# Will this change to a Trainium2 kernel pass its check?

The kernel runs 3 model parts in a row (ditxl, bertb, codegen350) on the 8 cores of one Trainium2 chip. It is written with Tile and Bass and kept as a source tree under src/, which a build step joins into one file. The check builds it, runs it in the instruction-level simulator with the race detector on, and compares the outputs with a reference. The source before the change passes.

## The change

~~~diff
--- a/src/ditxl/up.py
+++ b/src/ditxl/up.py
@@ -20,13 +20,14 @@
     t, s, act, n = k.t, k.s, k.act, c.CHUNKS[m]
     act.wait_ge(s.up_pe, 5 * u + m + 1)
     act.activation(t.d_hid[:n, m, :], k.bank(bank)[:n, :384], ACT.Gelu_apprx_tanh, bias=t.d_cols[:n, c.B_UP + m : c.B_UP + m + 1]).then_inc(s.up_act, 1)
-def late(k, m, bank):
+def late(k, m, bank, first=0, last_chunk=c.KC):
     t, s, pe, n = k.t, k.s, k.pe, c.CHUNKS[m]
     if m == 0:
         for p in range(c.PIECES):
             pe.wait_ge(getattr(s, f"x_h2_1{p}"), exchange.RECV)
         k.act.wait_ge(s.dn_pe, 9)
-    for j in range(c.KC):
+    for j in range(first, last_chunk):
         last = pe.matmul(k.bank(bank)[:n, :384], t.d_wup[:, j, 128 * m : 128 * m + n], t.d_h2a1[:, :, j, :], start=j == 0, stop=j == c.KC - 1)
-    last.then_inc(s.up_pe, 1)
+    if last_chunk == c.KC:
+        last.then_inc(s.up_pe, 1)
 
--- a/src/schedule.py
+++ b/src/schedule.py
@@ -60,20 +60,20 @@
     keys.turns(k, 0, (0, 4, 5))
     keys.turned(k, k.pe, 3)
     boproj.project(k)
-    up.late(k, 4, 2)
+    up.late(k, 4, 2, 0, 4)
     boproj.ln_start(k)
+    up.late(k, 4, 2, 4)
+    boproj.ln_end(k)
     k.pe.wait_ge(k.s.up_act, 8)
-    keys.turns(k, 3, (3,))
-    boproj.ln_end(k)
+    warm(k, 3, 3)
+    rot.ranks(k), rot.masks(k)
     k.act.preload_act_table(ACT.Gelu_apprx_tanh)
     up.gelu(k, 1, 3, 1), up.gelu(k, 1, 4, 2)
-    keys.turned(k, k.pe, 4)
     ff.up(k), ff.residual(k)
     k.act.preload_act_table_set("natural_log_exp_and_others")
-    keys.turns(k, 4, (6, 7))
+    keys.turns(k, 3, (6, 7))
     ff.down(k)
-    rot.ranks(k), rot.masks(k)
-    keys.turned(k, k.pe, 6)
+    keys.turned(k, k.pe, 5)
     ff.ln_start(k)
     down.down(k, 1, 0, 2)
     ff.ln_end(k)
@@ -84,13 +84,13 @@
     rot.rotation(k, 5)
     k.pe.wait_ge(k.s.bd_act, 5)
     k.pe.wait_ge(k.s.ro_act, 1)
-    keys.turns(k, 6, (6, 7, 0))
+    keys.turns(k, 5, (6, 7, 0))
     k.pe.wait_ge(k.s.ro_act, 2)
-    keys.turns(k, 9, (4,))
+    keys.turns(k, 8, (4,))
     k.pe.wait_ge(k.s.cr_dve, rot.COLUMNS)
-    keys.turns(k, 10, (5,))
-    keys.turned(k, k.pe, 9)
-    keys.turns(k, 11, (6,))
+    keys.turns(k, 9, (5,))
+    keys.turned(k, k.pe, 7)
+    keys.turns(k, 10, (6, 7))
     keys.turned(k, k.pe, 12)
     down.residual(k, 1)
 def codegen350(k):
--- a/src/stream_order.py
+++ b/src/stream_order.py
@@ -12,13 +12,13 @@
     g.rows(k)
     g.keys(k, 2)
     wait(s.x_mix0, RECV)
-    b.up(k, 0)
+    b.up(k, 0), b.up(k, 1)
     wait(s.at_pv, 2)
     wait(s.x_h2_02, RECV)
-    b.up(k, 1)
+    b.up(k, 2)
     wait(s.x_hand1, RECV)
     wait(s.op_pe, 10)
-    b.up(k, 2), b.up(k, 3), g.keys(k, 3), b.down(k, 0), g.keys(k, 0)
+    b.up(k, 3), g.keys(k, 3), b.down(k, 0), g.keys(k, 0)
     wait(s.x_bmix, RECV)
     b.down(k, 1), b.down(k, 2)
     wait(s.rd_pe, 3)
@@ -27,9 +27,8 @@
     g.qkv(k)
     wait(s.up_pe, 10)
     g.keys(k, 1)
-    wait(s.bu_pe, 3)
+    wait(s.x_hand_c, RECV)
     g.ff(k)
-    wait(s.x_hand_c, RECV)
     wait(s.bd_pe, 2)
     for i in range(4):
         g.values(k, i)
~~~

## Review

The diff reorders tensor-engine work in src/schedule.py and shifts the arguments of keys.turns and keys.turned. This read opens src/schedule.py from the top. What runs before and after the changed hunks in lines 1-80, and where do rot.ranks and rot.masks stand?

~~~text
$ cat -n src/schedule.py | sed -n '1,80p'
1	from concourse import mybir
2	from src.bertb import ff, qkv as bqkv
3	from src.bertb import heads as bheads
4	from src.bertb import oproj as boproj
5	from src.bertb import out as bout
6	from src.codegen350 import ff as cff
7	from src.codegen350 import keys, rot, scores
8	from src.codegen350 import qkv as cqkv
9	from src import stream_order as stream
10	from src.codegen350.load import COUNTS
11	from src.plan import FIRST, LOADED, SECOND, SUM
12	from src.common import exchange, setup
13	from src.common.warm import warm
14	from src.ditxl import columns, down, heads, ln1, load, mod, oproj, out, own, qkv, up
15	BF, ACT = mybir.dt.bfloat16, mybir.ActivationFunctionType
16	def first_vectors(k):
17	    mod.silu(k)
18	    load.short_rows(k)
19	    columns.first_biases(k, 6)
20	    mod.first(k, 7)
21	    load.late_rows(k)
22	def start(k):
23	    k.act.preload_act_table_set("exp_and_others")
24	    setup.constants(k)
25	    load.early(k)
26	    qkv.fixed(k)
27	    mod.cond(k, 7)
28	    k.act.preload_act_table_set("natural_log_exp_and_others")
29	    ln1.ln1(k, lambda: first_vectors(k), lambda: mod.first_total(k, 7))
30	    mod.apply_first(k)
31	def ditxl(k):
32	    heads.run(k)
33	    oproj.send_mix(k)
34	    mod.second_total(k, 4)
35	    own.own_rows(k, 4)
36	    bqkv.columns(k, 4)
37	    oproj.project(k, 0), oproj.ln2_start(k, 0), oproj.ln2_end(k, 0), oproj.send_h2(k, 0)
38	    oproj.project(k, 1)
39	    up.up(k, 0)
40	    oproj.ln2_start(k, 1)
41	    up.up(k, 1)
42	    oproj.ln2_end(k, 1), oproj.send_h2(k, 1)
43	    k.act.preload_act_table(ACT.Gelu_apprx_tanh)
44	    up.up(k, 2)
45	    bqkv.fixed(k)
46	    down.residual(k, 0)
47	    down.down(k, 0, 0, 6)
48	    down.down(k, 0, 6, 9)
49	    down.total(k, 0, 0), bqkv.hand_over(k, 0)
50	    down.total(k, 0, 1), bqkv.hand_over(k, 1)
51	    for m in range(3):
52	        up.late(k, m, m + 1), up.gelu(k, 1, m, m + 1)
53	    k.act.preload_act_table_set("natural_log_exp_and_others")
54	def bertb(k):
55	    bqkv.products(k), bqkv.empty(k)
56	    bheads.run(k, lambda: (down.total(k, 0, 2), boproj.residual(k)))
57	    boproj.send_mix(k, 8)
58	    up.late(k, 3, 1)
59	    k.pe.wait_ge(k.s.at_mix, 8)
60	    keys.turns(k, 0, (0, 4, 5))
61	    keys.turned(k, k.pe, 3)
62	    boproj.project(k)
63	    up.late(k, 4, 2)
64	    boproj.ln_start(k)
65	    k.pe.wait_ge(k.s.up_act, 8)
66	    keys.turns(k, 3, (3,))
67	    boproj.ln_end(k)
68	    k.act.preload_act_table(ACT.Gelu_apprx_tanh)
69	    up.gelu(k, 1, 3, 1), up.gelu(k, 1, 4, 2)
70	    keys.turned(k, k.pe, 4)
71	    ff.up(k), ff.residual(k)
72	    k.act.preload_act_table_set("natural_log_exp_and_others")
73	    keys.turns(k, 4, (6, 7))
74	    ff.down(k)
75	    rot.ranks(k), rot.masks(k)
76	    keys.turned(k, k.pe, 6)
77	    ff.ln_start(k)
78	    down.down(k, 1, 0, 2)
79	    ff.ln_end(k)
80	    cqkv.hand_over(k)
~~~

The lines show rot.ranks and rot.masks at line 75, after ff.down, and the old keys.turns(k, 3, (3,)) at line 66; the body of warm is not shown. This grep follows keys.turns, keys.turned, warm, ranks and masks from the diff. Where are they defined and called in src/?

~~~text
$ grep -rnE 'def (turns|turned|warm|ranks|masks|rotation|boproj|ln_start|ln_end|turn|scores)\b|warm\(|turned\(|turns\(|kt_(pe|dve|act)|COLUMNS|cr_dve' src
src/ditxl/qkv.py:43:def turn(k, h):
src/ditxl/ln1.py:11:def turn(k, j):
src/ditxl/ln1.py:36:        warm(k, 6, 2)
src/schedule.py:60:    keys.turns(k, 0, (0, 4, 5))
src/schedule.py:61:    keys.turned(k, k.pe, 3)
src/schedule.py:66:    keys.turns(k, 3, (3,))
src/schedule.py:70:    keys.turned(k, k.pe, 4)
src/schedule.py:73:    keys.turns(k, 4, (6, 7))
src/schedule.py:76:    keys.turned(k, k.pe, 6)
src/schedule.py:87:    keys.turns(k, 6, (6, 7, 0))
src/schedule.py:89:    keys.turns(k, 9, (4,))
src/schedule.py:90:    k.pe.wait_ge(k.s.cr_dve, rot.COLUMNS)
src/schedule.py:91:    keys.turns(k, 10, (5,))
src/schedule.py:92:    keys.turned(k, k.pe, 9)
src/schedule.py:93:    keys.turns(k, 11, (6,))
src/schedule.py:94:    keys.turned(k, k.pe, 12)
src/schedule.py:100:    k.pe.wait_ge(k.s.cr_dve, rot.ROT)
src/common/warm.py:1:def warm(k, bank, n):
src/common/sems.py:12:    "rows_c cr_pe cr_dve ck_pe ck_act ck_dve x_hand_c cl_pe cl_dve cl_act cq_pe cq_dve cq_act cs_pe cs_dve cs_act cf_pe cf_act cf_dve x_part x_out"
src/bertb/ff.py:58:def ln_start(k):
src/bertb/ff.py:61:def ln_end(k):
src/bertb/oproj.py:39:def ln_start(k):
src/bertb/oproj.py:42:def ln_end(k):
src/codegen350/scores.py:7:def scores(k):
src/codegen350/rot.py:3:def ranks(k):
src/codegen350/rot.py:7:        dve.memset(t.c_first[:], one).then_inc(s.cr_dve, 1)
src/codegen350/rot.py:8:        dve.memset(t.c_fr[:], one).then_inc(s.cr_dve, 1)
src/codegen350/rot.py:9:def masks(k):
src/codegen350/rot.py:15:        dve.memset(out, value).then_inc(s.cr_dve, 1)
src/codegen350/rot.py:16:def rotation(k, bank):
src/codegen350/rot.py:19:    dve.wait_ge(s.cr_dve, 11)
src/codegen350/rot.py:23:            dve.tensor_copy(t.c_row[:, 0, at], t.c_cs[:, 0, :]).then_inc(s.cr_dve, 1)
src/codegen350/rot.py:24:            dve.tensor_scalar(t.c_row[:, 1, at], t.c_cs[:, 1, :], -1.0 if odd else 1.0, None, ALU.mult).then_inc(s.cr_dve, 1)
src/codegen350/rot.py:25:    pe.wait_ge(s.cr_dve, 19)
src/codegen350/rot.py:32:    dve.tensor_copy(t.c_csc[:], ps).then_inc(s.cr_dve, 1)
src/codegen350/rot.py:33:    dve.tensor_copy(t.c_swap[:, :, 0], pairs[:, :, 1]).then_inc(s.cr_dve, 1)
src/codegen350/rot.py:34:    dve.tensor_copy(t.c_swap[:, :, 1], pairs[:, :, 0]).then_inc(s.cr_dve, 1)
src/codegen350/rot.py:35:    dve.wait_ge(s.cr_dve, 22)
src/codegen350/rot.py:36:    dve.tensor_scalar(t.c_swap[:], t.c_swap[:], t.c_csc[:, 1:2], None, ALU.mult).then_inc(s.cr_dve, 1)
src/codegen350/rot.py:37:    dve.wait_ge(s.cr_dve, 23)
(49 lines in all)
~~~

The lines of src/schedule.py stop at 80, while the last hunk of the diff changes later turns. In src/schedule.py the diff's codegen350 calls are made through keys and rot, imported at line 7. What do rot.ranks and rot.masks wait on, read and write, and which banks do they take?

~~~text
$ cat -n src/codegen350/rot.py | sed -n '1,75p'
1	from src.common.kernel import ALU
2	from src.codegen350 import config as c
3	def ranks(k):
4	    t, s, dve = k.t, k.s, k.dve
5	    for arm in dve.switch_core_id(n=128):
6	        one = 1.0 if arm.logical % 8 == 0 else 0.0
7	        dve.memset(t.c_first[:], one).then_inc(s.cr_dve, 1)
8	        dve.memset(t.c_fr[:], one).then_inc(s.cr_dve, 1)
9	def masks(k):
10	    t, s, dve = k.t, k.s, k.dve
11	    for out, value in (
12	        (t.c_rot4[:], 0.0), (t.c_row[:, 0, :], 1.0), (t.c_row[:, 1, :], 0.0), (t.c_one[:], 1.0), (t.c_hrow[:, 0, 0:64], 1.0), (t.c_hrow[:, 1, 64:128], 1.0),
13	        (t.c_hrow[:, 0, 64:128], 0.0), (t.c_hrow[:, 1, 0:64], 0.0), (t.c_p[:], 0.0),
14	    ):
15	        dve.memset(out, value).then_inc(s.cr_dve, 1)
16	def rotation(k, bank):
17	    t, s, dve, pe = k.t, k.s, k.dve, k.pe
18	    dve.wait_ge(s.rows_c, 48)
19	    dve.wait_ge(s.cr_dve, 11)
20	    for h in range(2):
21	        for odd in range(2):
22	            at = slice(64 * h + odd, 64 * h + 32, 2)
23	            dve.tensor_copy(t.c_row[:, 0, at], t.c_cs[:, 0, :]).then_inc(s.cr_dve, 1)
24	            dve.tensor_scalar(t.c_row[:, 1, at], t.c_cs[:, 1, :], -1.0 if odd else 1.0, None, ALU.mult).then_inc(s.cr_dve, 1)
25	    pe.wait_ge(s.cr_dve, 19)
26	    ps = k.bank(bank)[:, 0:2]
27	    for i in range(2):
28	        last = pe.matmul(ps[:, i : i + 1], t.c_row[:, i, :], t.c_one[:], start=True, stop=True)
29	    last.then_inc(s.cr_pe, 1)
30	    pairs = t.ident[:].rearrange("p (a two) -> p a two", two=2)
31	    dve.wait_ge(s.cr_pe, 1)
32	    dve.tensor_copy(t.c_csc[:], ps).then_inc(s.cr_dve, 1)
33	    dve.tensor_copy(t.c_swap[:, :, 0], pairs[:, :, 1]).then_inc(s.cr_dve, 1)
34	    dve.tensor_copy(t.c_swap[:, :, 1], pairs[:, :, 0]).then_inc(s.cr_dve, 1)
35	    dve.wait_ge(s.cr_dve, 22)
36	    dve.tensor_scalar(t.c_swap[:], t.c_swap[:], t.c_csc[:, 1:2], None, ALU.mult).then_inc(s.cr_dve, 1)
37	    dve.wait_ge(s.cr_dve, 23)
38	    swapped = t.c_swap[:].rearrange("p a two -> p (a two)")
39	    dve.scalar_tensor_tensor(t.c_rot[:], t.ident[:], t.c_csc[:, 0:1], swapped, ALU.mult, ALU.add).then_inc(s.cr_dve, 1)
40	    dve.wait_ge(s.cr_dve, 24)
41	    for i in range(4):
42	        h, r = i // 2, i % 2
43	        dve.tensor_copy(t.c_rot4[:, i, 64 * r : 64 * r + 64], t.c_rot[:, 64 * h : 64 * h + 64]).then_inc(s.cr_dve, 1)
44	COLUMNS, ROT = 20, 28
~~~

The diff renumbers the arguments of keys.turns and keys.turned, imported from src/codegen350 at line 7 of src/schedule.py. How does the first argument of turns choose a wait count, and what does turned wait for?

~~~text
$ cat -n src/codegen350/keys.py | sed -n '1,70p'
1	from src.common.kernel import BF
2	from src.common.stream import RING
3	from src.codegen350 import config as c
4	GROUPS = c.B // c.GROUP
5	def tile(k, b):
6	    t = k.t
7	    return (t.c_k0, t.c_k1, t.c_k2, t.c_k3)[b // c.PIECE], b % c.PIECE
8	def key_t(k, b):
9	    v, i = tile(k, b)
10	    return v[:, i, :]
11	ORDER = (6, 7, 8, 9, 10, 11, 0, 1, 2, 3, 4, 5)
12	def turn(k, r, bank):
13	    s, pe, engine = k.s, k.pe, (k.act, k.dve)[r % 2]
14	    first = c.GROUP * ORDER[r]
15	    v, i = tile(k, first)
16	    if i == 0:
17	        n = c.KEYS[first // c.PIECE]
18	        pe.wait_ge(k.ring[n % RING], 16 * (n // RING + 1))
19	    ps = k.bank(bank, dt=BF)
20	    for b in range(c.GROUP):
21	        last = pe.transpose(ps[:, 128 * b : 128 * b + 128], v[:, i + b, :], k.t.ident[:])
22	    last.then_inc(s.ck_pe, 1)
23	    engine.wait_ge(s.ck_pe, r + 1)
24	    out, src = v[:, i : i + c.GROUP, :], ps.rearrange("p (b n) -> p b n", n=128)
25	    if engine is k.act:
26	        engine.copy(out, src).then_inc(s.ck_act, 1)
27	    else:
28	        engine.tensor_copy(out, src).then_inc(s.ck_dve, 1)
29	def turns(k, first, banks):
30	    for i, bank in enumerate(banks):
31	        turn(k, first + i, bank)
32	def turned(k, engine, n):
33	    engine.wait_ge(k.s.ck_act, (n + 1) // 2)
34	    engine.wait_ge(k.s.ck_dve, n // 2)
~~~

rot.masks (lines 9-15) sets c_rot4, c_row, c_one, c_hrow and c_p to 0.0 or 1.0 on the vector engine with no wait, so moving it ahead of ff.up may overwrite another tile's bytes; turn (lines 12-28 of keys.py) alternates ACT and DVE by r, and turned makes an engine wait for the copies of the first n turns. Following c_rot4, where does src/codegen350/plan.py place these tiles?

~~~text
$ cat -n src/codegen350/plan.py | sed -n '1,75p'
1	from concourse import mybir
2	from src.common.arena import run
3	from src.codegen350.config import B, D, E, KC, PIECE, XC
4	BF, F32 = mybir.dt.bfloat16, mybir.dt.float32
5	CACHE = [128, PIECE, 128]
6	def consts(at):
7	    f, z = "load", "cout"
8	    return run(
9	        at,
10	        ("c_rot", [128, 128], BF, f, z), ("c_rot4", [128, 4, 128], BF, f, z), ("c_swap", [128, 64, 2], BF, f, z), ("c_row", [1, 2, 128], F32, f, z), ("c_cs", [1, 2, 16], BF, f, z),
11	        ("c_one", [1, 1], F32, f, z), ("c_csc", [128, 2], F32, f, z), ("c_hrow", [1, 2, 128], BF, f, z),
12	        ("c_first", [128, 1], F32, f, z), ("c_fr", [1, B], BF, f, z), ("c_bdn", [1, D], BF, f, z),
13	    )
14	def key(at, i, first):
15	    return run(at, (f"c_k{i}", CACHE, BF, first, "cattn"))
16	def received(at):
17	    return run(at, ("c_ya", [128, 8, XC, 48], BF, "boproj", "cqkv"))
18	def values(at, *pieces):
19	    return run(at, *((f"c_v{i}", CACHE, BF, "bout", "cattn") for i in pieces))
20	def wo(at):
21	    return run(at, ("c_wo", [128, 2, D], BF, "bout", "cout"))
22	def wqkv(at):
23	    return run(at, ("c_wqkv", [128, 3, KC, 128], BF, "bup", "cqkv"))
24	def weights(at):
25	    return run(at, ("c_wup", [128, KC, 512], BF, "bdn", "cattn"), ("c_wdn", [128, 4, D], BF, "bdn", "cout"))
26	def acts(at):
27	    f, x, h = "bdn", [128, XC, B], [128, B]
28	    return run(
29	        at,
30	        ("c_x", x, BF, "bout", "cout"), ("c_c", x, BF, "cqkv", "cqkv"), ("c_sq", x, BF, "cqkv", "cqkv"), ("c_rstd", h, F32, "cqkv", "cqkv"),
31	        ("c_t", x, BF, "cqkv", "cqkv"), ("c_hT", [128, KC, B], BF, "cqkv", "cattn"),
32	        ("c_q", h, BF, "cqkv", "cattn"), ("c_k", h, BF, "cqkv", "cattn"), ("c_v", [64, 2, B], BF, "cqkv", "cattn"), ("c_qbd", [128, 4, B], BF, "cqkv", "cattn"),
33	        ("c_z", [64, 2, B], BF, "cqkv", "cattn"), ("c_sb", [128, 2, B], BF, "cattn", "cattn"), ("c_nm", [B, 2], F32, "cattn", "cattn"),
34	        ("c_nmax", [B, 2], BF, "cattn", "cattn"), ("c_mrow", [1, 2, B], BF, "cattn", "cattn"), ("c_p", [128, 4, B], BF, f, "cattn"),
35	        ("c_ps", [128, 2, B], F32, "cattn", "cattn"), ("c_dd", [128, 2, B], F32, "cattn", "cattn"), ("c_u", [64, 2, B], F32, "cattn", "cattn"), ("c_mix", [128, 2, B], BF, "cattn", "cout"),
36	        ("c_hid", [128, 4, B], BF, "cattn", "cout"), ("c_xm", x, BF, "cqkv", "cout"), ("c_part", [B, D], BF, "cout", "cout"),
37	        ("c_pr", [B, 8, 128], BF, "cqkv", "cout"), ("c_blk", [B, 128], BF, "cout", "cout"), ("c_y", [B, 8, 128], BF, "cqkv", "cout"),
38	    )
~~~

The memory of c_rot4, c_row, c_one, c_hrow and c_p decides whether the earlier memsets are safe, and src/schedule.py imports FIRST, LOADED, SECOND and SUM from src/plan.py at line 11. Which bases and which live tiles does src/plan.py give, and how are codegen350 tiles joined to those of bertb?

~~~text
$ cat -n src/plan.py | sed -n '1,80p'
1	from concourse import mybir
2	from src.common.arena import BASE, END, run
3	from src.bertb import plan as b
4	from src.codegen350 import plan as c
5	from src.ditxl import plan as d
6	BF, F32 = mybir.dt.bfloat16, mybir.dt.float32
7	f, z = "load", "cout"
8	CONST, at = run(
9	    0,
10	    ("ident", [128, 128], BF, f, z), ("ones", [128, 128], BF, f, z), ("ident_f", [128, 128], F32, f, z), ("eps6", [128, 1], F32, f, z), ("eps5", [128, 1], F32, f, z),
11	)
12	D_COLS, at = d.columns(at)
13	B_COLS, at = b.columns(at)
14	C_CONSTS, EARLY_AT = c.consts(at)
15	EARLY, MIDDLE_AT = d.early(EARLY_AT)
16	D_FF, b_ff_at = d.ff(EARLY_AT)
17	B_FF, k0_at = b.ff(b_ff_at)
18	K0, k0_end = c.key(k0_at, 0, "oproj")
19	B_ROUND0, round0_end = b.over_round0(EARLY_AT)
20	C_RECEIVED, received_end = c.received(round0_end)
21	C_WO, _ = c.wo(EARLY_AT)
22	C_WEIGHTS, weights_end = c.weights(b_ff_at)
23	MIDDLE, ROWS_AT = d.middle(MIDDLE_AT)
24	ff_at = MIDDLE_AT + 20736
25	B_OVER_WO, over_wo_end = b.over_wo(MIDDLE_AT)
26	V012, _ = c.values(MIDDLE_AT, 0, 1, 2)
27	V3, _ = c.values(b_ff_at + 18432, 3)
28	C_VALUES = C_RECEIVED + V012 + V3 + C_WO
29	B_OVER_UP, k1_at = b.over_up(ff_at)
30	K1, k1_end = c.key(k1_at, 1, "bup")
31	ROWS, FIRST_AT = d.rows(ROWS_AT)
32	B_ACTS, acts_end = b.acts(ROWS_AT)
33	B_FIRST, k2_at = b.first(FIRST_AT)
34	C_WQKV, _ = c.wqkv(FIRST_AT)
35	C_ACTS, c_acts_end = c.acts(FIRST_AT + 13824)
36	K2, k3_at = c.key(k2_at, 2, "load")
37	K3, end = c.key(k3_at, 3, "load")
38	PLAN = CONST + D_COLS + B_COLS + C_CONSTS + EARLY + D_FF + B_FF + C_VALUES + C_WEIGHTS + MIDDLE + B_ROUND0 + B_OVER_WO + B_OVER_UP
39	PLAN += C_WQKV + ROWS + B_ACTS + B_FIRST + C_ACTS + K0 + K1 + K2 + K3
40	FREE = END - BASE - end
41	assert received_end <= EARLY_AT + 2 * 6912 and k0_end <= MIDDLE_AT and weights_end <= k0_at and over_wo_end <= ff_at and k1_end <= ff_at + 10368
42	assert c_acts_end <= k2_at and acts_end <= FIRST_AT, (c_acts_end - k2_at, acts_end - FIRST_AT)
43	assert FREE >= 0, FREE
44	LOADED = {"late_v": {"c_v0", "c_v1", "c_v2", "c_v3", "c_wo"}}
45	LATE = LOADED["late_v"]
46	NEW = {"c_nmax", "c_mrow", "c_ps", "c_dd", "c_u", "c_mix", "c_part", "b_out"}
47	SUM = {"c_part", "c_pr", "c_blk", "c_y", "ident"}
48	FIRST = {n for n, *_ in PLAN} - LATE - NEW - SUM | {"ident"}
49	SECOND = NEW | LATE | {"c_sb", "c_nm", "c_p", "c_xm", "c_z", "c_v", "c_hid", "c_wdn", "c_hrow", "c_fr", "c_bdn", "ones", "ident", "b_y"}
~~~

The diff moves rot.masks ahead of ff.up, ff.residual and ff.down, called in src/schedule.py lines 71-74 from src/bertb. Which banks, semaphores and tiles do ff.up, ff.down, ln_start and ln_end use, and on which engines?

~~~text
$ cat -n src/bertb/ff.py | sed -n '1,75p'
1	from src.common.kernel import ACT, ALU
2	from src.common.norm_t import Norm, affine, center, copies, mean_pe, scaled, variance
3	from src.common.stream import RING
4	from src.bertb import config as c
5	UP, DOWN, STATS = (3, 0, 1), (4, 5), (6, 7)
6	PER = c.HC // 3
7	def up(k):
8	    t, s, pe, act = k.t, k.s, k.pe, k.act
9	    pe.wait_ge(s.rows_u, 16)
10	    at = lambda q, i: k.bank(UP[q])[:, c.L * i : c.L * i + c.L]
11	    for q in range(3):
12	        if q == 2:
13	            pe.wait_ge(s.up_act, 9)
14	        for i in range(PER):
15	            m = PER * q + i
16	            pe.matmul(at(q, i), t.b_up[:], t.ident[: c.HC, m : m + 1].to_broadcast([c.HC, c.L]), start=i == 0, stop=False, skip_group_check=True)
17	    for q in range(3):
18	        for i in range(PER):
19	            m = PER * q + i
20	            if m % 6 == 0:
21	                n = c.WUP[m // 6]
22	                w = (t.b_wup0, t.b_wup1, t.b_wup2, t.b_wup3)[m // 6]
23	                pe.wait_ge(k.ring[n % RING], 16 * (n // RING + 1))
24	            for j in range(c.KC):
25	                if m == 0:
26	                    pe.wait_ge(s.bo_dve, 7 + j)
27	                last = pe.matmul(at(q, i), w[:, j, 128 * (m % 6) : 128 * (m % 6) + 128], t.b_x1[:, j, :], start=False, stop=j == c.KC - 1, skip_group_check=True)
28	        last.then_inc(s.bu_pe, 1)
29	        act.wait_ge(s.bu_pe, q + 1)
30	        act.activation(t.b_hid[:, PER * q : PER * q + PER, :], k.bank(UP[q])[:, : PER * c.L].rearrange("p (m l) -> p m l", l=c.L), ACT.Gelu_apprx_tanh).then_inc(s.bu_act, 1)
31	def residual(k):
32	    t, s, dve = k.t, k.s, k.dve
33	    dve.wait_ge(s.bo_dve, 12)
34	    dve.tensor_tensor(t.b_x1b[:], t.b_x1[:], t.b_cols[:, c.B_DOWN : c.B_DOWN + 6].unsqueeze(2).to_broadcast([128, c.KC, c.L]), ALU.add).then_inc(s.bd_dve, 1)
35	def down(k):
36	    t, s, pe, dve = k.t, k.s, k.pe, k.dve
37	    for q in range(3):
38	        pe.wait_ge(s.bu_act, q + 1)
39	        for n in ((0, 1), (2,), (3,))[q]:
40	            n = c.WDN[n]
41	            pe.wait_ge(k.ring[n % RING], 16 * (n // RING + 1))
42	        for f in range(c.KC):
43	            out = k.bank(DOWN[f // 3])[:, c.L * (f % 3) : c.L * (f % 3) + c.L]
44	            for j in range(PER * q, PER * q + PER):
45	                w = (t.b_wdn0, t.b_wdn1, t.b_wdn2, t.b_wdn3)[j // 6]
46	                last = pe.matmul(out, w[:, j % 6, 128 * f : 128 * f + 128], t.b_hid[:, j, :], start=j == 0 and f % 3 == 0, stop=j == c.HC - 1, skip_group_check=True)
47	            if q == 2 and f % 3 == 2:
48	                last.then_inc(s.bd_pe, 1)
49	    dve.wait_ge(s.bd_dve, 1)
50	    for g in range(2):
51	        dve.wait_ge(s.bd_pe, g + 1)
52	        f = slice(3 * g, 3 * g + 3)
53	        out = k.bank(DOWN[g])[:, : 3 * c.L].rearrange("p (f l) -> p f l", l=c.L)
54	        dve.tensor_tensor(t.b_r[:, f, :], out, t.b_x1b[:, f, :], ALU.add).then_inc(s.bd_dve, 1)
55	def ln(k):
56	    t, s = k.t, k.s
57	    return Norm(t.b_r[:], t.b_rb[:], t.b_c[:], t.b_sq[:], t.b_rstd[:], t.b_t[:], t.eps5[:], c.D, STATS, (s.bd_pe, s.bd_dve, s.bd_act), {"pe": 2, "dve": 1, "act": 0})
58	def ln_start(k):
59	    m = ln(k)
60	    copies(k, m, 2), mean_pe(k, m, 2), center(k, m, 2)
61	def ln_end(k):
62	    m, t = ln(k), k.t
63	    variance(k, m, 2), scaled(k, m, 2), affine(k, m, 2, t.b_y[:], t.b_cols[:, c.G_M : c.G_M + 6], t.b_cols[:, c.B_M : c.B_M + 6])
~~~

src/bertb/ff.py gives UP banks 3, 0, 1, DOWN 4, 5, STATS 6, 7; src/plan.py puts c_p in C_ACTS from FIRST_AT + 13824, over the run of b.first, and its first phase is bdn. Which bertb tiles lie where, in particular b_hid, b_x1 and the b_wup pieces loaded earlier by the diff?

~~~text
$ cat -n src/bertb/plan.py | sed -n '1,70p'
1	from concourse import mybir
2	from src.common.arena import run
3	from src.bertb.config import D, E, FF, HC, KC, L, NT, ROWS, T
4	BF, F32 = mybir.dt.bfloat16, mybir.dt.float32
5	def columns(at):
6	    return run(at, ("b_rows", [ROWS, 128], BF, "load", "qkv"), ("b_cols", [128, ROWS], F32, "qkv", "cout"), ("b_up", [HC, 128], BF, "load", "bup"))
7	UP, DN = [128, KC, 768], [128, 6, D]
8	def first(at):
9	    return run(
10	        at,
11	        ("b_wqkv", [128, 3, KC, 128], BF, "load", "bqkv"), ("b_wo", [128, KC, D], BF, "load", "boproj"), ("b_pT", [128, 2, NT, T], BF, "battn", "battn"),
12	        ("b_wup0", UP, BF, "load", "bup"), ("b_wup1", UP, BF, "load", "bup"),
13	    )
14	def ff(at):
15	    return run(at, ("b_wup2", UP, BF, "oproj", "bup"), ("b_wup3", UP, BF, "oproj", "bup"), ("b_wdn0", DN, BF, "oproj", "bdn"))
16	def over_round0(at):
17	    return run(at, ("b_wdn3", DN, BF, "bqkv", "bdn"))
18	def over_wo(at):
19	    return run(at, ("b_wdn1", DN, BF, "upc", "bdn"), ("b_wdn2", DN, BF, "upc", "bdn"), ("b_out", [L, D], BF, "bout", "bout"))
20	def over_up(at):
21	    return run(at, ("b_hid", [128, HC, L], BF, "bup", "bdn"), ("b_x1b", [128, KC, L], F32, "bup", "bdn"))
22	def acts(at):
23	    ch = [128, KC, L]
24	    return run(
25	        at,
26	        ("b_xa", [128, 8, KC, L], BF, "upc", "bqkv"),
27	        *((f"b_{n}{h}", [128, T], BF, "upc", "battn") for n in ("qT", "kT") for h in range(2)),
28	        ("b_vT", [128, T], BF, "bqkv", "bqkv"), ("b_vA", [128, NT, 2, E + 1], BF, "upc", "battn"),
29	        ("b_nmax", [128, 2 * NT], BF, "battn", "battn"), ("b_rec", [128, NT, 1], F32, "battn", "battn"),
30	        ("b_mix", [128, NT, 128], BF, "battn", "battn"), ("b_mr", [L, 8, 128], BF, "upc", "boproj"), ("b_mT", ch, BF, "boproj", "boproj"),
31	        ("b_xb", ch, F32, "bqkv", "boproj"), ("b_r", ch, F32, "boproj", "bdn"), ("b_rb", ch, BF, "boproj", "bdn"), ("b_c", ch, BF, "boproj", "bdn"),
32	        ("b_sq", ch, BF, "boproj", "bdn"), ("b_rstd", [128, L], F32, "boproj", "bdn"), ("b_t", ch, BF, "boproj", "bdn"),
33	        ("b_x1", ch, BF, "boproj", "bdn"), ("b_y", ch, BF, "bdn", "bout"),
34	    )
~~~

b_wup1 moves ahead of waits on at_pv and x_h2_02 and b_wup2 ahead of x_hand1 and op_pe, and src/plan.py places b_wup2 and b_wup3 over bytes of d.early, behind the end of d.ff, and b_wup0 and b_wup1 behind the end of d.rows. Which ditxl tiles do these runs hold, with which shapes and last phases?

~~~text
$ cat -n src/ditxl/plan.py | sed -n '1,75p'
1	from concourse import mybir
2	from src.common.arena import run
3	from src.ditxl.config import D, E, KC, L, M1, M2, NT, ROWS, T
4	BF, F32 = mybir.dt.bfloat16, mybir.dt.float32
5	def columns(at):
6	    col = [128, KC]
7	    return run(
8	        at,
9	        ("d_rows", [ROWS, 128], BF, "load", "ln1"), ("d_cols", [128, ROWS], F32, "ln1", "cattn"), ("d_bm", [128, M2], F32, "ln1", "attn"),
10	        ("d_rows1", [M1, 128], BF, "load", "ln1"), ("d_b1", [128, M1], F32, "ln1", "ln1"), ("d_cond", [2, 128], BF, "load", "ln1"), ("d_cc", [128, 2], F32, "ln1", "ln1"),
11	        ("d_th", [128, 2], F32, "ln1", "ln1"), ("d_half", [128, 2], F32, "ln1", "ln1"), ("d_silu", [128, 2], BF, "ln1", "attn"),
12	        ("d_m1", [128, M1], F32, "ln1", "ln1"), ("d_m1r", [M1, 128], F32, "ln1", "ln1"),
13	        ("d_sh1", col, F32, "ln1", "qkv"), ("d_sc1", col, F32, "ln1", "qkv"),
14	        ("d_m2", [128, M2], F32, "qkv", "attn"), ("d_m2r", [M2, 128], F32, "qkv", "attn"),
15	        ("d_mod", [128, 4, KC], F32, "attn", "cattn"), ("d_mbo", col, F32, "attn", "oproj"), ("d_mbd", col, F32, "attn", "cattn"),
16	        ("d_st", [128, NT, 3, 6], F32, "ln1", "ln1"), ("d_mv", [128, NT, 2], F32, "ln1", "ln1"), ("d_rs", [128, NT], F32, "ln1", "ln1"),
17	        ("d_nmax", [128, 2 * NT], BF, "attn", "attn"), ("d_rec", [128, NT, 1], F32, "attn", "attn"),
18	    )
19	def early(at):
20	    x, at = run(at, ("d_x", [128, NT, D], BF, "load", "ln1"), ("d_xh", [128, 3, D], BF, "ln1", "ln1"))
21	    p, _ = run(x[0][3], ("d_pT", [128, 2, NT, T], BF, "attn", "attn"))
22	    qk, _ = run(x[0][3], ("d_qk", [128, NT, 288], BF, "qkv", "qkv"))
23	    xt, at = run(at, ("d_xT", [128, KC, T], BF, "ln1", "ln1"), ("d_wm1", [128, 128 * M1], BF, "load", "ln1"), ("d_wm1b", [16, 128 * M1], BF, "load", "ln1"))
24	    w, _ = run(xt[0][3], ("d_wm2", [128, 128 * M2], BF, "qkv", "attn"), ("d_wm2b", [16, 128 * M2], BF, "qkv", "attn"))
25	    rest, at = run(
26	        at,
27	        ("d_hT", [128, KC, T], BF, "ln1", "qkv"), ("d_wqkv", [128, 3, KC, 144], BF, "load", "qkv"),
28	        *((f"d_{n}T{h}", [128, T], BF, "load", "attn") for n in "qk" for h in range(2)), ("d_vA", [128, NT, 2, E + 1], BF, "load", "attn"),
29	    )
30	    return x + p + qk + xt + w + rest, at
31	def middle(at):
32	    return run(at, ("d_wo", [128, KC, D], BF, "load", "oproj"), ("d_wup", [128, KC, 576], BF, "load", "boproj"), ("d_wdn", [128, 5, D], BF, "load", "cqkv"))
33	def rows(at):
34	    ch, f = [128, 2, KC, L], "oproj"
35	    first, mid = run(
36	        at,
37	        ("d_mix", [128, NT, 144], BF, "attn", "attn"), ("d_mr", [L, 2, 8, 144], BF, "load", f), ("d_xo", [2 * L, D], BF, "load", f),
38	        ("d_xb", ch, F32, "attn", f), ("d_mT", ch, BF, f, f), ("d_rb", ch, BF, f, f), ("d_c", ch, BF, f, f),
39	        ("d_sq", ch, BF, f, f), ("d_rstd", [128, 2, L], F32, f, f), ("d_t", ch, BF, f, f),
40	    )
41	    blocks, _ = run(mid, ("d_m1a", [M1, 8, 128], F32, "load", "ln1"), ("d_m2a", [M2, 8, 128], F32, "load", "attn"))
42	    last, end = run(
43	        mid,
44	        ("d_h2", ch, BF, f, "upn"), ("d_out", [L, 2, D], BF, "upn", "cattn"), ("d_r", ch, F32, f, "cattn"), ("d_y", ch, BF, "dnc", "cattn"),
45	    )
46	    return first + blocks + last, end
47	def ff(at):
48	    every = [128, 8, KC, L]
49	    return run(
50	        at,
51	        ("d_h2a0", every, BF, "oproj", "upn"), ("d_pr0", every, BF, "oproj", "upn"), ("d_h2a1", every, BF, "oproj", "boproj"),
52	        ("d_hid", [128, 5, 384], BF, "upc", "cqkv"), ("d_part", every, BF, "dnc", "cattn"), ("d_pr1", every, BF, "oproj", "cattn"),
53	    )
~~~

The offsets need constants such as KC, L, HC, B and XC, which plan files import from the config files. Which values do those names have in src/, and where do the diff's x_mix0 and x_hand_c appear?

~~~text
$ grep -rnE 'x_hand_c|x_mix0|s\.at_pv|op_pe|x_h2_0|x_h2_|bu_pe|^(KC|L|HC|H|B|D|E|XC|PIECE|PIECES|GROUP|T|R|N|M|WUP|WDN|KEYS|CHUNKS|RING|BASE|END|HAND|[A-Z_, ]+) = .*[0-9]' src
src/ditxl/down.py:5:BANKS = ((0, 4, 5), (1, 2, 3))
src/ditxl/down.py:6:SUM_BANKS = ((6, 7, 6), (1, 2, 1))
src/ditxl/config.py:1:D, T, E, FF = 1152, 768, 72, 4608
src/ditxl/config.py:2:KC = 9
src/ditxl/config.py:3:NT = 6
src/ditxl/config.py:4:SCALE = 0.11785113
src/ditxl/config.py:5:EPS = 1e-6
src/ditxl/config.py:6:HID = 576
src/ditxl/config.py:7:CHUNKS = [128, 128, 128, 128, 64]
src/ditxl/config.py:8:L = 48
src/ditxl/config.py:9:HALVES = (1, 0)
src/ditxl/config.py:10:PIECES = 3
src/ditxl/config.py:11:AUG = 96
src/ditxl/config.py:13:B_MOD, B_O, B_DOWN, B_V, B_UP, B_Q, B_K, ROWS = 0, 36, 45, 54, 63, 68, 70, 72
src/ditxl/up.py:5:BANKS = (1, 2, 3, 6, 7)
src/ditxl/up.py:10:    pe.wait_ge(getattr(s, f"x_h2_0{p}"), exchange.RECV)
src/ditxl/up.py:27:            pe.wait_ge(getattr(s, f"x_h2_1{p}"), exchange.RECV)
src/ditxl/load.py:30:ROW_DMAS = 8
src/ditxl/qkv.py:4:TILE_BANK = (6, 7, 0, 1, 2, 3)
src/ditxl/qkv.py:5:V_BANK = (4, 5)
src/ditxl/qkv.py:6:TURN_BANK = ((6, 0), (2, 6))
src/ditxl/qkv.py:15:FIXED = 7
src/ditxl/out.py:4:BANKS = ((0, 4), (1, 2))
src/ditxl/oproj.py:6:PE, DVE, ACT = 6, 15, 6
src/ditxl/oproj.py:7:TURN = (0, 4)
src/ditxl/oproj.py:8:GROUP = ((1, 2, 3), (5, 0, 4))
src/ditxl/oproj.py:9:STATS = ((6, 7), (5, 0))
src/ditxl/oproj.py:14:        exchange.scatter(k, t.d_mr[:, u], t.d_mix[64 * h : 64 * h + 64], (s.x_mix0, s.x_mix1)[u], "R (S a) j f -> S (a j) R f")
src/ditxl/oproj.py:19:    pe.wait_ge((s.x_mix0, s.x_mix1)[u], exchange.RECV)
src/ditxl/oproj.py:24:    last.then_inc(s.op_pe, 1)
src/ditxl/oproj.py:25:    dve.wait_ge(s.op_pe, PE * u + 1)
src/ditxl/oproj.py:37:        last.then_inc(s.op_pe, 1)
src/ditxl/oproj.py:38:        dve.wait_ge(s.op_pe, PE * u + 2 + g)
src/ditxl/oproj.py:46:    return Norm(t.d_r[:, u], t.d_rb[:, u], t.d_c[:, u], t.d_sq[:, u], t.d_rstd[:, u], t.d_t[:, u], t.eps6[:], c.D, STATS[u], (s.op_pe, s.op_dve, s.op_act), base)
src/ditxl/oproj.py:60:        exchange.gather(k, (t.d_h2a0, t.d_h2a1)[u][:, :, f, :], t.d_h2[:, u, f, :], getattr(s, f"x_h2_{u}{p}"), "R p k l -> S p R k l", sent=s.sent_h2)
src/schedule.py:15:BF, ACT = mybir.dt.bfloat16, mybir.ActivationFunctionType
src/schedule.py:81:    k.pool.wait_ge(k.s.x_hand_c, exchange.RECV)
src/common/arena.py:3:BASE, END = 16512, 229344
src/common/arena.py:4:BANK = 512
src/common/arena.py:5:BANKS = 8
(100 lines in all)
~~~

b.first holds b_wqkv, b_wo, b_pT, then b_wup0 and b_wup1, live to bup, over the bytes of C_ACTS, where c_p begins only at bdn; the bertb and codegen350 constants were cut off, and the shape of b_wup0 needs KC. Which values have B, XC, KC, D, T, NT, and how does run in arena.py step addresses?

~~~text
$ grep -rnE '^(B|XC|KC|D|E|T|L|HC|NT|PIECE|GROUP|B, [A-Z, ]+|D, [A-Z, ]+|[A-Z]+, B[A-Z, ]*|KC, [A-Z, ]+|T, [A-Z, ]+) = |def run\(at|round_up|align|itemsize|prod\(|dtype_size|nbytes|size = |size\(|at \+?= |at \+|// 32|\+ 31' src
src/ditxl/config.py:1:D, T, E, FF = 1152, 768, 72, 4608
src/ditxl/config.py:2:KC = 9
src/ditxl/config.py:3:NT = 6
src/ditxl/config.py:8:L = 48
src/ditxl/plan.py:20:    x, at = run(at, ("d_x", [128, NT, D], BF, "load", "ln1"), ("d_xh", [128, 3, D], BF, "ln1", "ln1"))
src/ditxl/plan.py:23:    xt, at = run(at, ("d_xT", [128, KC, T], BF, "ln1", "ln1"), ("d_wm1", [128, 128 * M1], BF, "load", "ln1"), ("d_wm1b", [16, 128 * M1], BF, "load", "ln1"))
src/ditxl/plan.py:25:    rest, at = run(
src/ditxl/mod.py:35:    dve.wait_ge(s.md_pe, pe_at + 1)
src/ditxl/mod.py:39:    pe.wait_ge(s.md_dve, dve_at + 1)
src/ditxl/mod.py:42:    dve.wait_ge(s.md_pe, pe_at + 2)
src/ditxl/mod.py:44:    k.pool.wait_ge(s.md_dve, dve_at + 2)
src/ditxl/mod.py:48:    pe.wait_ge(s.md_dve, dve_at + 2)
src/ditxl/load.py:21:    whole = lambda at, v, n: sp.dma_start(r[at : at + n, :], v.rearrange("(n p) -> n p", p=128)).then_inc(k.s.rows_d, 16)
src/ditxl/qkv.py:52:            at = 144 * i + c.E * h
src/ditxl/qkv.py:53:            last = pe.matmul(ps[: c.E, 128 * n : 128 * n + 128], t.d_qk[:, n, at : at + c.E], t.ident[:], start=True, stop=True)
src/ditxl/qkv.py:58:    at = (c.B_Q, c.B_K)[i] + h
src/ditxl/qkv.py:59:    ps, bias = k.bank(TURN_BANK[h][i], 2)[: c.E, : c.T], t.d_cols[: c.E, at : at + 1]
src/ditxl/oproj.py:8:GROUP = ((1, 2, 3), (5, 0, 4))
src/common/arena.py:8:def nbytes(shape, dtype):
src/common/arena.py:12:    return -(-n // 32) * 32
src/common/arena.py:13:def run(at, *entries):
src/common/arena.py:17:        at += nbytes(shape, dtype)
src/common/arena.py:20:    rows = [(n, o, o + nbytes(s, d), PHASES.index(a), PHASES.index(z)) for n, s, d, o, a, z in plan]
src/plan.py:8:CONST, at = run(
src/plan.py:12:D_COLS, at = d.columns(at)
src/plan.py:13:B_COLS, at = b.columns(at)
src/plan.py:16:D_FF, b_ff_at = d.ff(EARLY_AT)
src/plan.py:17:B_FF, k0_at = b.ff(b_ff_at)
src/plan.py:24:ff_at = MIDDLE_AT + 20736
src/plan.py:27:V3, _ = c.values(b_ff_at + 18432, 3)
src/plan.py:29:B_OVER_UP, k1_at = b.over_up(ff_at)
src/plan.py:33:B_FIRST, k2_at = b.first(FIRST_AT)
src/plan.py:36:K2, k3_at = c.key(k2_at, 2, "load")
src/plan.py:41:assert received_end <= EARLY_AT + 2 * 6912 and k0_end <= MIDDLE_AT and weights_end <= k0_at and over_wo_end <= ff_at and k1_end <= ff_at + 10368
src/build.py:85:        at = f"{path_of(self.name)}:{getattr(n, 'lineno', 0)}"
src/bertb/ff.py:10:    at = lambda q, i: k.bank(UP[q])[:, c.L * i : c.L * i + c.L]
src/bertb/config.py:1:D, T, E, FF = 768, 384, 64, 3072
src/bertb/config.py:2:KC, NT, L = 6, 3, 48
src/bertb/config.py:6:HC = 24
src/bertb/load.py:12:        sp.dma_start(t.b_rows[at : at + n, :], k.ins[name].rearrange("(n p) -> n p", p=128)).then_inc(k.s.rows_b, 16)
(53 lines in all)
~~~

bertb has T 384, NT 3, KC 6, D 768, and arena.py line 12 rounds each tile to 32 bytes, so b_wup0 starts at FIRST_AT + 13824 + 4608; the codegen350 constants were not shown. Which B, XC and KC apply to C_ACTS, so that the bytes of c_p can be set against b_wup0?

~~~text
$ cat -n src/codegen350/config.py | sed -n '1,40p'
1	D, B, E = 1024, 96, 64
2	KC, XC = 8, 6
3	SUMS = [0, 1, 2, 3, 4, 5, 0, 1]
4	SCALE = 0.125
5	EPS = 1e-5
6	PIECE = 24
7	GROUP = 8
8	KEYS = (31, 35, 24, 29)
~~~

The config gives B 96, XC 6, KC 8. Tiles of C_ACTS ahead of c_p total 9280 bytes, so c_p is FIRST_AT + 23104 to 23872; b_wup0 is FIRST_AT + 18432 to 27648. The overlap is real. The moved stream waits in stream_order.py were not opened beyond the diff and stay open. Does the check report the overlap as a data race?

## Verdict

1. The change splits up.late, renumbers key turns, issues b_wup pieces and c_wup/c_wdn under other waits, and moves rot.masks ahead of ff.up.
2. rot.py:9-15 clears c_p on DVE without any wait. plan.py:34 of codegen350 lets c_p live from bdn. Ahead of it: four 1152-byte tiles, 384, 1536, 192 twice, 384, 768, 384, 384, 32 twice, 384, total 9280. With src/plan.py:35, c_p is FIRST_AT + 23104 to 23872.
3. bertb/plan.py:11-12 puts b_wup0 at 13824 + 4608 = 18432, size 9216, live to bup. c_p lies inside it, in row j=3.
4. Before, DVE reached masks after ff.down, whose bd_pe waits (ff.py:51) follow the PE reads. Now masks follow boproj.ln_end on DVE, while PE reads b_wup0 at ff.py:27 after its waits on rows_u, up_act, the ring and bo_dve 7+j. Nothing orders the memset after those reads: the risk that weighs most, and it likely fires.
5. Key banks: r3, r4 take 6, 7; turned 5 precedes r5, r6 there; turned 7 covers r5, r6 before r10, r11 (keys.py:32-34). The key banks are closed. Bank 3 passes on PE from warm to ff.up.
6. Open: stream waits (b_wup1, b_wup2, x_hand_c) and the bank 2 group split around ln_start; both weigh less. b_wup1 has first phase load; the x_hand_c wait already stood ahead of the values.

Forecast: data race.

## The check

~~~text
tile_stack_ditxl_bertb_codegen350.py: 43 modules, 1822 lines
E   concourse.bass_interp.WorkerRaceCondition: Worker process crashed during simulation: 1 (exit code 1), 2 (exit code 1), 3 (exit code 1), 4 (exit code 1), 5 (exit code 1), 6 (exit code 1), 7 (exit code 1), 8 (exit code 1)
E   Worker 1 raised bass_rust.RaceCondition: Single-core race (core 0)
E   WRITE(timed_kernel/c_p_237) without proper synchronization with prior op READ(timed_kernel/b_wup0_220) which is PE instruction #1010, but this WRITE is only synchronized with PE instructions through #979.
E   Prior Instruction I-3643 :  PE Matmult wait:S[bo_dve]>=10 out=[dt.float32@banks_set+1536:[[4096, 128], [1, 48]]] in=[dt.bfloat16@timed_kernel/b_x1_215_set+144:[[288, 128], [1, 48]], dt.bfloat16@timed_kernel/b_wup0_220_set+2304:[[4608, 128], [1, 128]]] start_tensor_calc=False stop_tensor_calc=False tile_size=(128, 128) tile_position=(0, 0)  layer=timed_kernel
E   Current Instruction I-3603 : DVE Memset out=[dt.uint32@timed_kernel/c_p_237_set:[[192, 128], [1, 192]]] mode=Const constant=0  update:S[cr_dve]++1 layer=timed_kernel
E   Prior READ AP: PhysicalAccessPattern(ap=[[4608, 128], [1, 128]], offset=2304, dtype=dt.bfloat16, dynamic_ap_info=None, memref='timed_kernel/b_wup0_220', memsetref='timed_kernel/b_wup0_220_set', shape_register=None, bass_ap=None)
E   Current WRITE AP: PhysicalAccessPattern(ap=[[192, 128], [1, 192]], offset=0, dtype=dt.uint32, dynamic_ap_info=None, memref='timed_kernel/c_p_237', memsetref='timed_kernel/c_p_237_set', shape_register=None, bass_ap=None)
E   Shadow view of prior READ:1786
E   Shadow view of current WRITE:1832
E   Prior Instruction Traceback:
E     File "test_sim_stack_ditxl_bertb_codegen350.py", line 1161, in test_tile_stack_ditxl_bertb_codegen350
E       _rtest()
E     File "test_sim_stack_ditxl_bertb_codegen350.py", line 867, in test_tile_stack_ditxl_bertb_codegen350
E       _ret = tile_stack_ditxl_bertb_codegen350_kernel(tc, ins, outs)
E     File "src/main.py:27, in tile_stack_ditxl_bertb_codegen350_kernel
E       schedule__program(k)
E     File "src/schedule.py:137, in schedule__program
E       schedule__bertb(k)
E     File "src/schedule.py:72, in schedule__bertb
E       bertb_ff__up(k), bertb_ff__residual(k)
E     File "src/bertb/ff.py:27, in bertb_ff__up
E       last = pe.matmul(at(q, i), w[:, j, 128 * (m % 6) : 128 * (m % 6) + 128], t.b_x1[:, j, :], start=False, stop=j == bertb_config__KC - 1, skip_group_check=True)
E   Current Instruction Traceback:
E     File "test_sim_stack_ditxl_bertb_codegen350.py", line 1161, in test_tile_stack_ditxl_bertb_codegen350
E       _rtest()
E     File "test_sim_stack_ditxl_bertb_codegen350.py", line 867, in test_tile_stack_ditxl_bertb_codegen350
E       _ret = tile_stack_ditxl_bertb_codegen350_kernel(tc, ins, outs)
E     File "src/main.py:27, in tile_stack_ditxl_bertb_codegen350_kernel
E       schedule__program(k)
E     File "src/schedule.py:137, in schedule__program
E       schedule__bertb(k)
E     File "src/schedule.py:69, in schedule__bertb
E       codegen350_rot__ranks(k), codegen350_rot__masks(k)
E     File "src/codegen350/rot.py:15, in codegen350_rot__masks
E       dve.memset(out, value).then_inc(s.cr_dve, 1)
E   caused by RuntimeError: in instruction I-3603: OpDebugInfo(OpDebugInfoData { op_name: None, tensorizer_id: None, filename: Some("tile_stack_ditxl_bertb_codegen350.py"), lineno: Some(890), bass_funcname: Some("codegen350_rot__masks"), kernel_name: Some("test_tile_stack_ditxl_bertb_codegen350:timed_kernel"), 
E   (The other workers' errors are in this exception's `raised`, and on stderr.)
1 failed
~~~

## Finding the cause

The check named a DVE write of c_p not ordered after PE reads of b_wup0, which confirms the overlap. The stream waits left open could still fail behind that error. In the changed src/stream_order.py, which waits now stand ahead of b.up, g.ff and the other loads?

~~~text
$ cat -n src/stream_order.py | sed -n '1,45p'
1	from src.bertb import load as b
2	from src.codegen350 import load as g
3	from src.common.exchange import RECV
4	from src.ditxl import load as d
5	def stream(k):
6	    s, wait = k.s, k.sp.wait_ge
7	    d.first(k)
8	    d.rows(k)
9	    d.second(k)
10	    b.rows(k)
11	    b.first(k)
12	    g.rows(k)
13	    g.keys(k, 2)
14	    wait(s.x_mix0, RECV)
15	    b.up(k, 0), b.up(k, 1)
16	    wait(s.at_pv, 2)
17	    wait(s.x_h2_02, RECV)
18	    b.up(k, 2)
19	    wait(s.x_hand1, RECV)
20	    wait(s.op_pe, 10)
21	    b.up(k, 3), g.keys(k, 3), b.down(k, 0), g.keys(k, 0)
22	    wait(s.x_bmix, RECV)
23	    b.down(k, 1), b.down(k, 2)
24	    wait(s.rd_pe, 3)
25	    b.down(k, 3)
26	    wait(s.bo_pe, 3)
27	    g.qkv(k)
28	    wait(s.up_pe, 10)
29	    g.keys(k, 1)
30	    wait(s.x_hand_c, RECV)
31	    g.ff(k)
32	    wait(s.bd_pe, 2)
33	    for i in range(4):
34	        g.values(k, i)
35	    g.out(k)
36	    wait(s.late_v, 96)
~~~

c_p alone of the tiles set by memset in src/codegen350/rot.py lies outside the consts run, so its memset could be split from the others. This grep follows the c_p and cr_dve names of that file. Which readers and writers of c_p and which other cr_dve counts does src/ hold?

~~~text
$ grep -rnE 'c_p\b|cr_dve|rot\.(masks|ranks|COLUMNS|ROT)|rot_masks' src
src/schedule.py:69:    rot.ranks(k), rot.masks(k)
src/schedule.py:90:    k.pe.wait_ge(k.s.cr_dve, rot.COLUMNS)
src/schedule.py:100:    k.pe.wait_ge(k.s.cr_dve, rot.ROT)
src/common/sems.py:12:    "rows_c cr_pe cr_dve ck_pe ck_act ck_dve x_hand_c cl_pe cl_dve cl_act cq_pe cq_dve cq_act cs_pe cs_dve cs_act cf_pe cf_act cf_dve x_part x_out"
src/plan.py:49:SECOND = NEW | LATE | {"c_sb", "c_nm", "c_p", "c_xm", "c_z", "c_v", "c_hid", "c_wdn", "c_hrow", "c_fr", "c_bdn", "ones", "ident", "b_y"}
src/codegen350/plan.py:34:        ("c_nmax", [B, 2], BF, "cattn", "cattn"), ("c_mrow", [1, 2, B], BF, "cattn", "cattn"), ("c_p", [128, 4, B], BF, f, "cattn"),
src/codegen350/scores.py:53:        act.activation(t.c_p[at, 2 * h : 2 * h + 2, :], ps[at, 2 * h : 2 * h + 2, :], ACT.Exp, scale=c.SCALE).then_inc(s.cs_act, 1)
src/codegen350/scores.py:62:        last = pe.matmul(den, t.ones[:], by_head(t.c_p[:])[:, :, r, :], start=r == 0, stop=r == 1)
src/codegen350/scores.py:66:        last = pe.matmul(out[:, :, b], v, t.c_p[:, :, b], start=True, stop=True)
src/codegen350/rot.py:7:        dve.memset(t.c_first[:], one).then_inc(s.cr_dve, 1)
src/codegen350/rot.py:8:        dve.memset(t.c_fr[:], one).then_inc(s.cr_dve, 1)
src/codegen350/rot.py:13:        (t.c_hrow[:, 0, 64:128], 0.0), (t.c_hrow[:, 1, 0:64], 0.0), (t.c_p[:], 0.0),
src/codegen350/rot.py:15:        dve.memset(out, value).then_inc(s.cr_dve, 1)
src/codegen350/rot.py:19:    dve.wait_ge(s.cr_dve, 11)
src/codegen350/rot.py:23:            dve.tensor_copy(t.c_row[:, 0, at], t.c_cs[:, 0, :]).then_inc(s.cr_dve, 1)
src/codegen350/rot.py:24:            dve.tensor_scalar(t.c_row[:, 1, at], t.c_cs[:, 1, :], -1.0 if odd else 1.0, None, ALU.mult).then_inc(s.cr_dve, 1)
src/codegen350/rot.py:25:    pe.wait_ge(s.cr_dve, 19)
src/codegen350/rot.py:32:    dve.tensor_copy(t.c_csc[:], ps).then_inc(s.cr_dve, 1)
src/codegen350/rot.py:33:    dve.tensor_copy(t.c_swap[:, :, 0], pairs[:, :, 1]).then_inc(s.cr_dve, 1)
src/codegen350/rot.py:34:    dve.tensor_copy(t.c_swap[:, :, 1], pairs[:, :, 0]).then_inc(s.cr_dve, 1)
src/codegen350/rot.py:35:    dve.wait_ge(s.cr_dve, 22)
src/codegen350/rot.py:36:    dve.tensor_scalar(t.c_swap[:], t.c_swap[:], t.c_csc[:, 1:2], None, ALU.mult).then_inc(s.cr_dve, 1)
src/codegen350/rot.py:37:    dve.wait_ge(s.cr_dve, 23)
src/codegen350/rot.py:39:    dve.scalar_tensor_tensor(t.c_rot[:], t.ident[:], t.c_csc[:, 0:1], swapped, ALU.mult, ALU.add).then_inc(s.cr_dve, 1)
src/codegen350/rot.py:40:    dve.wait_ge(s.cr_dve, 24)
src/codegen350/rot.py:43:        dve.tensor_copy(t.c_rot4[:, i, 64 * r : 64 * r + 64], t.c_rot[:, 64 * h : 64 * h + 64]).then_inc(s.cr_dve, 1)
~~~

b.up is called with a piece number in the diff, and the loads of the pieces may name their own waits. This grep follows that name into the weight config and loaders. How do WUP and WDN of src/ditxl number the ring, and which wait guards each load?

~~~text
$ grep -rnE 'WUP|WDN|KEYS|RING\b|def (up|down|keys|ff|values|qkv|wait|send|stream|load)\(' src
src/ditxl/down.py:3:from src.common.stream import RING
src/ditxl/down.py:7:def down(k, u, first, last_chunk):
src/ditxl/down.py:11:            for i in (c.WDN, c.WDN + 1):
src/ditxl/down.py:12:                pe.wait_ge(k.ring[i % RING], 16 * (i // RING + 1))
src/ditxl/stats.py:3:from src.common.stream import RING
src/ditxl/stats.py:8:    dve.wait_ge(k.ring[i % RING], 16 * (i // RING + 1))
src/ditxl/config.py:14:X, WM1, WK, WO, WM2, XO, WUP, WDN = (0, 1, 4, 5, 6, 7), 2, 8, 9, 11, 13, 15, 16
src/ditxl/plan.py:47:def ff(at):
src/ditxl/mod.py:4:from src.common.stream import RING
src/ditxl/mod.py:25:    pe.wait_ge(k.ring[load % RING], 16 * (load // RING + 1))
src/ditxl/mod.py:31:    pe.wait_ge(k.ring[load % RING], 16 * (load // RING + 1))
src/ditxl/own.py:2:from src.common.stream import RING
src/ditxl/own.py:8:        pe.wait_ge(k.ring[i % RING], 16 * (i // RING + 1))
src/ditxl/up.py:3:from src.common.stream import RING
src/ditxl/up.py:6:def up(k, p):
src/ditxl/up.py:9:        pe.wait_ge(k.ring[c.WUP % RING], 16 * (c.WUP // RING + 1))
src/ditxl/load.py:1:from src.common.stream import RING, issue, issue_by_rank
src/ditxl/load.py:11:    k.act.wait_ge(k.ring[x % RING], 16 * (x // RING + 1))
src/ditxl/load.py:48:    issue(k, c.WUP, [(t.d_wup[:], kp(g("w_up"))), (t.d_wdn[:, :4, :], kp(wdn[0:512, :])), (t.d_wdn[:64, 4, :], wdn[512:576, :])])
src/ditxl/qkv.py:2:from src.common.stream import RING
src/ditxl/qkv.py:19:    pe.wait_ge(k.ring[c.WK % RING], 16 * (c.WK // RING + 1))
src/ditxl/oproj.py:4:from src.common.stream import RING
src/ditxl/oproj.py:30:            pe.wait_ge(k.ring[i % RING], 16 * (i // RING + 1))
src/common/stream.py:1:RING = 8
src/common/stream.py:2:NAMES = [f"stream{i}" for i in range(RING)]
src/common/stream.py:5:        if i >= RING:
src/common/stream.py:6:            k.sp.wait_ge(k.ring[i % RING], 16 * (i // RING))
src/common/stream.py:7:        k.sp.dma_start(dst, src).then_inc(k.ring[i % RING], 16)
src/common/stream.py:10:        if i >= RING:
src/common/stream.py:11:            k.sp.wait_ge(k.ring[i % RING], 16 * (i // RING))
src/common/stream.py:14:            k.sp.dma_start(dst, src).then_inc(k.ring[i % RING], 16)
src/stream_order.py:5:def stream(k):
src/build.py:158:def load(name):
src/bertb/ff.py:3:from src.common.stream import RING
src/bertb/ff.py:7:def up(k):
src/bertb/ff.py:21:                n = c.WUP[m // 6]
src/bertb/ff.py:23:                pe.wait_ge(k.ring[n % RING], 16 * (n // RING + 1))
src/bertb/ff.py:35:def down(k):
src/bertb/ff.py:40:            n = c.WDN[n]
src/bertb/ff.py:41:            pe.wait_ge(k.ring[n % RING], 16 * (n // RING + 1))
(63 lines in all)
~~~

The grep showed c_p written by masks and by the exponential in scores.py:53, with cr_dve counts 11, 19, 22, 23, 24 and the two constants, so the total must stay. c_wqkv, loaded by g.qkv ahead of g.ff, runs from FIRST_AT to FIRST_AT + 6144 and so ends short of b_wup0. Does the check pass once the clear of c_p alone stands behind ff.down?

The message names the DVE memset of c_p (src/codegen350/rot.py:15) against the PE read of b_wup0 at j=3 (src/bertb/ff.py:27). c_p lies at FIRST_AT + 23104 to 23872, inside b_wup0 at FIRST_AT + 18432 to 27648, and the plan lets it live only from bdn. The change put rot.masks at src/schedule.py:69, ahead of ff.up, where the DVE queue reaches it after boproj.ln_end and rot.ranks, synchronized with PE through #979 while the read is #1010. In the old order masks followed ff.down, whose DVE waits on bd_pe (ff.py:51) come after all matmuls of ff.up on PE. The other tiles set by masks lie in the consts run, which lives from load, so their early clear is not concerned.

~~~diff
--- a/src/codegen350/rot.py
+++ b/src/codegen350/rot.py
@@ -10,9 +10,11 @@
     t, s, dve = k.t, k.s, k.dve
     for out, value in (
         (t.c_rot4[:], 0.0), (t.c_row[:, 0, :], 1.0), (t.c_row[:, 1, :], 0.0), (t.c_one[:], 1.0), (t.c_hrow[:, 0, 0:64], 1.0), (t.c_hrow[:, 1, 64:128], 1.0),
-        (t.c_hrow[:, 0, 64:128], 0.0), (t.c_hrow[:, 1, 0:64], 0.0), (t.c_p[:], 0.0),
+        (t.c_hrow[:, 0, 64:128], 0.0), (t.c_hrow[:, 1, 0:64], 0.0),
     ):
         dve.memset(out, value).then_inc(s.cr_dve, 1)
+def clear_p(k):
+    k.dve.memset(k.t.c_p[:], 0.0).then_inc(k.s.cr_dve, 1)
 def rotation(k, bank):
     t, s, dve, pe = k.t, k.s, k.dve, k.pe
     dve.wait_ge(s.rows_c, 48)
--- a/src/schedule.py
+++ b/src/schedule.py
@@ -73,6 +73,7 @@
     k.act.preload_act_table_set("natural_log_exp_and_others")
     keys.turns(k, 3, (6, 7))
     ff.down(k)
+    rot.clear_p(k)
     keys.turned(k, k.pe, 5)
     ff.ln_start(k)
     down.down(k, 1, 0, 2)
~~~

The race on c_p and b_wup0 should go away, and cr_dve should still reach 11 before rotation, since 2 + 8 early increments and 1 later one stay in DVE order. The kernel likely passes; the stream waits moved by the change are the place where another failure could still appear.

~~~text
tile_stack_ditxl_bertb_codegen350.py: 43 modules, 1825 lines
Relative error of output 0 in the simulator: 2.491e-03
Relative error of output 1 in the simulator: 5.698e-03
Relative error of output 2 in the simulator: 7.306e-03
1 passed
~~~

The fix was run again with one part left out at a time (lines of the changed kernel):
- src/codegen350/rot.py:13: needed; without it: E   concourse.bass_interp.WorkerRaceCondition: Worker process crashed during simulation: 1 (exit code 1), 2 (exit code 1), 3 (exit code 1), 4 (exit code 1), 5 (exit code 1), 6 (exit code 1), 7 (exit c
- src/codegen350/rot.py:16: needed; without it: 
- src/schedule.py:76: needed; without it: E   concourse._compat.FailWithoutRetryException: tile_critical(done=...) section critical_252_layers (traced at src/schedule.py:133): no instruction of the body reads or writes timed_kernel/c_p_237: n

## Why

By the plan files, c_p falls inside the bytes of b_wup0, which lives to phase bup, while c_p starts at bdn. The change called rot.masks ahead of ff.up in src/schedule.py, so the DVE memset of c_p no longer stood behind the bd_pe waits in ff.down. The check reported RaceCondition: this write was synchronized with PE only through #979, while the read of b_wup0 at src/bertb/ff.py:27 was #1010. Moving only the c_p memset behind ff.down, with rot.ranks and the other memsets of masks left early, passed. To carry away: in these runs the c_p memset raced when queued on DVE ahead of ff.down's bd_pe waits, and held when queued behind them, as in the source before the change and in the version that passed.

Read before the verdict: src/schedule.py:1-80, src/codegen350/rot.py:1-75, src/codegen350/keys.py:1-70, src/codegen350/plan.py:1-75, src/plan.py:1-80, src/bertb/ff.py:1-75, src/bertb/plan.py:1-70, src/ditxl/plan.py:1-75, src/codegen350/config.py:1-40.
